# Will this change to a Trainium2 kernel pass its check?

The kernel runs 3 model parts in a row (pe, gru, lumina) on the 8 cores of one Trainium2 chip. It is written with Tile and Bass and kept as a source tree under src/, which a build step joins into one file. The check builds it, runs it in the instruction-level simulator with the race detector on, and compares the outputs with a reference. The source before the change passes.

## The change

~~~diff
--- a/src/gru/section.py
+++ b/src/gru/section.py
@@ -36,8 +36,8 @@
             if step + 1 < c.STEPS:
                 drive.share(nc, a, t, s, step + 1, 1)
                 down_e(nc, a, t, s, e, 7)
-                warm(nc, a, t, 0 if step < 2 else 4)
             recur.turn_state(nc, a, t, k, s, step, "on")
+            warm(nc, a, t, 2 if step < 4 else 0)
         out.last(nc, a, t, s)
         s.dn.wait(nc.sync, 1)
         tk |= l_load.gate_up(nc, t, ins, stream)
--- a/src/pe/attention.py
+++ b/src/pe/attention.py
@@ -6,22 +6,28 @@
 AX = mybir.AxisListType
 BLOCKS = (512, 768, 1024, 0, 256)
 Q, PER = 256, 5
-PAIRS = (0, 4, 6)
+PAIRS = (6, 4, 0)
 AB = ("A", "B")
 FLOOR, UNSAFE = 2.0**-60, 2.0**-58
 def head(h):
     return slice(64 * h, 64 * h + 64)
+def pair_of(n):
+    if n < PER:
+        return (0, 4)[n % 2], n - 2
+    return PAIRS[(n - PER) % 3], n - 3 if n > PER else -1
 def scores(nc, a, t, s, n):
-    b, pair = n // PER, PAIRS[n % 3]
-    s.ex.wait(nc.tensor, n - 2)
+    b, (pair, before) = n // PER, pair_of(n)
+    s.ex.wait(nc.tensor, before + 1)
     if n == 0:
+        s.ro.wait(nc.tensor, 10)
+        s.nq.wait(nc.tensor, 2)
+        s.fr.wait(nc.tensor, 3)
+        s.ht.wait(nc.tensor, 10)
+    if n == 1:
+        s.t1.wait(nc.tensor, 5)
+    if n == PER:
         s.ro.wait(nc.tensor, 12)
         s.nq.wait(nc.tensor, 3)
-        s.ht.wait(nc.tensor, 10)
-        s.fr.wait(nc.tensor, 3)
-    if n == 1:
-        s.t1.wait(nc.tensor, 6)
-    if n == 2:
         s.vv.wait(nc.tensor, 5)
     q = slice(BLOCKS[b], BLOCKS[b] + Q)
     for kt in range(2):
@@ -33,14 +39,15 @@
     s.kb.wait(nc.scalar, 5)
     s.st2.wait(nc.scalar, n + 1)
     s.po.wait(nc.scalar, n - 2)
-    s.ex.up(nc.scalar.activation(t["PT"][:, n % 3, :], a.bank(PAIRS[n % 3], 1024), AF.Exp, bias=t["ksm"][:, 7:8], scale=c.SCALE))
+    s.ex.up(nc.scalar.activation(t["PT"][:, n % 3, :], a.bank(pair_of(n)[0], 1024), AF.Exp, bias=t["ksm"][:, 7:8], scale=c.SCALE))
 def weigh(nc, a, t, s, n):
     b = n // PER
     s.ex.wait(nc.tensor, n + 1)
     if n % PER == 0:
         s.nd.wait(nc.tensor, 2 * b - 2)
-        s.vv.wait(nc.tensor, 5)
         s.nk.wait(nc.tensor, 3)
+        s.nq.wait(nc.tensor, 3 if b else 0)
+    s.vv.wait(nc.tensor, 5 if n == PER - 1 else 4)
     for kt in range(2):
         j = 2 * (n % PER) + kt
         for h in range(2):
@@ -79,11 +86,12 @@
     s.fm.up(v.tensor_reduce(out=t["fm"][0:1, 6:7], in_=row, axis=AX.X, op=ALU.min))
     s.fm.wait(v, 7)
     s.fm.up(v.tensor_scalar(t["flag"][:, :], t["fm"][0:1, 6:7], UNSAFE, None, ALU.is_le))
-def programs(nc, a, t, k, s):
+def programs(nc, a, t, k, s, late):
     steps = PER * len(BLOCKS)
     for n in range(2):
         scores(nc, a, t, s, n)
     for n in range(steps):
+        late(n)
         if n + 2 < steps:
             scores(nc, a, t, s, n + 2)
         exponentials(nc, a, t, s, n)
--- a/src/pe/front.py
+++ b/src/pe/front.py
@@ -4,28 +4,22 @@
 from src.pe import attention, ln_a, load, proj, qkv
 from src.pe import config as c
 PE = """H12 T0 H3 T1 H2 B K0 T2 Q0 V0 T3 V1 x0 y0 c0 c1 c2 T4 c3 c4 c5 T5 K1 Q1 T6 k0 q0 T7 k1 V2 x1 T8 q1 y1 V3 T9
-        K2 V4 k2 Q2 x2 q2 y2"""
-ACT = "T0 W T1 B K0 T2 Q0 D0 V0 T3 V1 D1 c0 c1 c2 T4 y0 c3 c4 c5 T5 K1 Q1 T6 T7 V2 T8 y1 V3 T9 K2 V4 Q2 y2"
+        K2 x2 k2"""
+ACT = "T0 W T1 B K0 T2 Q0 D0 V0 T3 V1 D1 c0 c1 c2 T4 y0 c3 c4 c5 T5 K1 Q1 T6 T7 V2 T8 y1 V3 T9 K2"
 DVE = """S0 G0 S1 N0 G1 A W S2 N1 G2 S3 N2 G3 S4 N3 G4 F0 x0 y0 S5 N4 G5 X0 S6 N5 G6 S7 N6 G7 S8 N7 G8 S9 N8 G9 F1 x1 y1
-         k0 q0 N9 X1 k1 q1 x2 k2 X2 Z y2 q2"""
+         k0 q0 N9 X1 k1 q1 x2 X2 Z k2"""
+LATE = (("V4", "V4", ""), ("Q2", "Q2", "y2"), ("y2 q2", "y2", "q2"))
 UNIT = {"K": lambda g: 2 * g, "Q": lambda g: 2 * g + 1}
 NORM = {"x": "K", "y": "Q"}
 def steps(order):
     for step in order.split():
         yield step[0], int(step[1:] or 0)
 def section(tc, a, t, k, ins, stream):
-    nc = tc.nc
+    nc, tk = tc.nc, {}
     s = Sems(tc, "pf", own="ws fin", pe="bm tr ct pj rt nr pv st2 po fl", act="be ht cd cs qb nq vv ex",
              dve="fr vec st ag hr t1 qc ro sq nk kb cl fm rc nd kl", pool="ve rs wo")
-    done = {}
-    a.used.clear()
-    with tc.tile_critical(name="pe_front", done=done):
-        tk = load.first(nc, t, ins, stream)
-        nc.scalar.preload_act_table_set("natural_log_exp_and_others")
-        tk |= load.second(nc, t, ins, stream, tk)
-        for i in range(c.TILES):
-            ln_a.rstd(nc, t, k, s, i)
-        for op, i in steps(PE):
+    def pe(order):
+        for op, i in steps(order):
             if op == "T":
                 ln_a.transpose(nc, a, t, k, s, i)
             elif op == "B":
@@ -42,7 +36,8 @@
                 qkv.project(nc, a, t, s, UNIT[op](i))
             else:
                 qkv.rotate(nc, a, t, k, s, UNIT[op.upper()](i))
-        for op, i in steps(ACT):
+    def act(order):
+        for op, i in steps(order):
             if op == "D":
                 qkv.duplicate(nc, t, s, stream, tk, i)
             elif op == "W":
@@ -59,7 +54,8 @@
                 qkv.store_norms(nc, a, t, s, 2 * i + 1)
             else:
                 qkv.add_bias(nc, a, t, s, UNIT[op](i))
-        for op, i in steps(DVE):
+    def dve(order):
+        for op, i in steps(order):
             if op == "S":
                 ln_a.stats(nc, t, s, stream, tk, i)
             elif op == "G":
@@ -80,11 +76,25 @@
                 ln_a.scale_weights(nc, t, s, stream, tk, nc.vector, range(3, 8))
             else:
                 qkv.combine(nc, a, t, s, UNIT[op.upper()](i))
-        attention.programs(nc, a, t, k, s)
+    def late(n):
+        for engine, order in zip((pe, act, dve), LATE[n] if n < len(LATE) else ()):
+            engine(order)
+    done = {}
+    a.used.clear()
+    with tc.tile_critical(name="pe_front", done=done):
+        tk.update(load.first(nc, t, ins, stream))
+        nc.scalar.preload_act_table_set("natural_log_exp_and_others")
+        tk.update(load.second(nc, t, ins, stream, tk))
+        for i in range(c.TILES):
+            ln_a.rstd(nc, t, k, s, i)
+        pe(PE)
+        act(ACT)
+        dve(DVE)
+        attention.programs(nc, a, t, k, s, late)
         s.vv.wait(nc.sync, 5)
         s.ro.wait(nc.sync, 12)
         tk["w_down"] = load.down(nc, t, ins, stream, 1)
-        tk |= l_load.modulation(nc, t, ins, stream)
+        tk.update(l_load.modulation(nc, t, ins, stream))
         proj.fold_scale(nc, t, s, stream, tk)
         close(nc, a, s, done, "dve act pe pool")
     return tk
--- a/src/pe/qkv.py
+++ b/src/pe/qkv.py
@@ -3,6 +3,8 @@
 from src.pe import config as c
 AF = mybir.ActivationFunctionType
 ALU = mybir.AluOpType
+def turn_bank(m):
+    return 7 if m == 5 else 4 + m % 2
 def unit(m):
     at, n = c.GROUPS[m // 2]
     return (0 if m % 2 else 1), at, n, ("QA", "QB") if m % 2 else ("KA", "KB")
@@ -53,14 +55,14 @@
     s.qb.wait(nc.tensor, m + 1)
     s.cs.wait(nc.tensor, 6)
     s.t1.wait(nc.tensor, m - 1)
-    s.rt.up(nc.tensor.matmul(a.bank(4 + m % 2, n), lhsT=k.rot, rhs=t["qk0"][:, col, at : at + n], start=True, stop=True))
+    s.rt.up(nc.tensor.matmul(a.bank(turn_bank(m), n), lhsT=k.rot, rhs=t["qk0"][:, col, at : at + n], start=True, stop=True))
 def combine(nc, a, t, s, m):
     col, at, n, names = unit(m)
     cols = slice(at, at + n)
     q, tmp = t["qk0"][:, col, cols], t["rope_tmp"][:, m % 2, 0:n]
     s.cs.wait(nc.vector, 6)
     s.rt.wait(nc.vector, m + 1)
-    s.t1.up(nc.vector.tensor_tensor(out=tmp, in0=a.bank(4 + m % 2, n), in1=t["sinT"][:, cols], op=ALU.mult))
+    s.t1.up(nc.vector.tensor_tensor(out=tmp, in0=a.bank(turn_bank(m), n), in1=t["sinT"][:, cols], op=ALU.mult))
     s.qc.up(nc.vector.tensor_tensor(out=q, in0=q, in1=t["cosT"][:, cols], op=ALU.mult))
     s.qc.wait(nc.vector, m + 1)
     for h, name in enumerate(names):
~~~

## Review

The change moves the last Q unit and the V4 projection into the attention loop and remaps score banks. This read is to find out how src/pe/attention.py orders scores, exponentials and weighing before the change.

~~~text
$ cat -n src/pe/attention.py | sed -n '1,80p'
1	from concourse import mybir
2	from src.common import attend
3	from src.pe import config as c
4	AF = mybir.ActivationFunctionType
5	ALU = mybir.AluOpType
6	AX = mybir.AxisListType
7	BLOCKS = (512, 768, 1024, 0, 256)
8	Q, PER = 256, 5
9	PAIRS = (0, 4, 6)
10	AB = ("A", "B")
11	FLOOR, UNSAFE = 2.0**-60, 2.0**-58
12	def head(h):
13	    return slice(64 * h, 64 * h + 64)
14	def scores(nc, a, t, s, n):
15	    b, pair = n // PER, PAIRS[n % 3]
16	    s.ex.wait(nc.tensor, n - 2)
17	    if n == 0:
18	        s.ro.wait(nc.tensor, 12)
19	        s.nq.wait(nc.tensor, 3)
20	        s.ht.wait(nc.tensor, 10)
21	        s.fr.wait(nc.tensor, 3)
22	    if n == 1:
23	        s.t1.wait(nc.tensor, 6)
24	    if n == 2:
25	        s.vv.wait(nc.tensor, 5)
26	    q = slice(BLOCKS[b], BLOCKS[b] + Q)
27	    for kt in range(2):
28	        j = 2 * (n % PER) + kt
29	        for h, x in enumerate(AB):
30	            last = nc.tensor.matmul(a.bank(pair + h, Q, at=Q * kt), lhsT=t["K" + x][:, 128 * j : 128 * j + 128], rhs=t["Q" + x][:, q], start=True, stop=True)
31	    s.st2.up(last)
32	def exponentials(nc, a, t, s, n):
33	    s.kb.wait(nc.scalar, 5)
34	    s.st2.wait(nc.scalar, n + 1)
35	    s.po.wait(nc.scalar, n - 2)
36	    s.ex.up(nc.scalar.activation(t["PT"][:, n % 3, :], a.bank(PAIRS[n % 3], 1024), AF.Exp, bias=t["ksm"][:, 7:8], scale=c.SCALE))
37	def weigh(nc, a, t, s, n):
38	    b = n // PER
39	    s.ex.wait(nc.tensor, n + 1)
40	    if n % PER == 0:
41	        s.nd.wait(nc.tensor, 2 * b - 2)
42	        s.vv.wait(nc.tensor, 5)
43	        s.nk.wait(nc.tensor, 3)
44	    for kt in range(2):
45	        j = 2 * (n % PER) + kt
46	        for h in range(2):
47	            last = nc.tensor.matmul(a.bank(2 + b % 2, Q, at=Q * h), lhsT=t["V"][:, j, 64 * h : 64 * h + 128], rhs=t["PT"][:, n % 3, 512 * h + Q * kt : 512 * h + Q * kt + Q],
48	                                    start=j == 0 and h == 0, stop=j == c.TILES - 1, skip_group_check=True)
49	    s.po.up(last)
50	def slots(t, b, h):
51	    at = BLOCKS[b]
52	    if at < c.FIRST:
53	        return t["send_e"][head(h), at // 64 : at // 64 + 4, :], lambda x: x.rearrange("p (r i) -> p r i", r=4)
54	    step = (at - c.FIRST) // 128
55	    out = t["send_g"][head(h), :, :].rearrange("p r (t i) -> p t r i", t=6)[:, step : step + 2, :, :]
56	    return out, lambda x: x.rearrange("p (t r i) -> p t r i", t=2, r=8)
57	def divide(nc, a, t, s, b):
58	    v, bank = nc.vector, 2 + b % 2
59	    s.po.wait(v, PER * b + PER)
60	    cl, rc = t["cl"][:, b % 2, :], t["rc"][:, b % 2, :]
61	    for h in range(2):
62	        s.cl.up(v.tensor_scalar(cl[head(h)], a.bank(bank, Q, rows=head(1 - h), at=Q * h), FLOOR, None, ALU.max))
63	    s.cl.wait(v, 2 * b + 2)
64	    s.fm.up(v.tensor_reduce(out=t["fm"][:, b : b + 1], in_=cl, axis=AX.X, op=ALU.min))
65	    s.rc.up(v.reciprocal(rc, cl))
66	    s.rc.wait(v, b + 1)
67	    for h in range(2):
68	        out, cut = slots(t, b, h)
69	        s.nd.up(attend.weigh(nc, out, cut(a.bank(bank, Q, rows=head(h), at=Q * h)), cut(rc[head(h)])))
70	def report(nc, a, t, k, s):
71	    v = nc.vector
72	    s.fm.wait(v, 5)
73	    s.fm.up(v.tensor_reduce(out=t["fm"][:, 5:6], in_=t["fm"][:, 0:5], axis=AX.X, op=ALU.min))
74	    s.fm.wait(nc.tensor, 6)
75	    s.ex.wait(nc.tensor, PER * len(BLOCKS))
76	    row = a.bank(0, 128, rows=slice(0, 1))
77	    s.fl.up(nc.tensor.matmul(row, lhsT=t["fm"][:, 5:6], rhs=k.ident32[:, :], start=True, stop=True))
78	    s.fl.wait(v, 1)
79	    s.fm.up(v.tensor_reduce(out=t["fm"][0:1, 6:7], in_=row, axis=AX.X, op=ALU.min))
80	    s.fm.wait(v, 7)
~~~

Of src/pe/qkv.py, only the parts in the diff have been printed so far. This read is to find out which banks, tiles and semaphores src/pe/qkv.py uses for K and Q units and rotation.

~~~text
$ cat -n src/pe/qkv.py | sed -n '1,80p'
1	from concourse import mybir
2	from src.common import rope
3	from src.pe import config as c
4	AF = mybir.ActivationFunctionType
5	ALU = mybir.AluOpType
6	def unit(m):
7	    at, n = c.GROUPS[m // 2]
8	    return (0 if m % 2 else 1), at, n, ("QA", "QB") if m % 2 else ("KA", "KB")
9	def frame(nc, t, s, part):
10	    for name, half in ((("QA", 64), ("QB", 0)), (("KA", 64), ("KB", 0)))[part]:
11	        last = nc.vector.memset(t[name][half : half + 64, :], 0.0)
12	    s.fr.up(last)
13	    if part:
14	        s.fr.wait(nc.vector, 2)
15	        for name, row in (("KA", 64), ("KB", 0)):
16	            last = nc.vector.memset(t[name][row : row + 1, :], 1.0)
17	        s.fr.up(last)
18	def duplicate(nc, t, s, stream, tk, j):
19	    for ticket in tk["cs"][3 * j : 3 * j + 3]:
20	        stream.need(nc.scalar, ticket)
21	    for h in range(2):
22	        s.cd.up(rope.duplicate(nc, t["csrow"], t["csdup"], c.TILES, j, h))
23	def block(x):
24	    return x // 3, *((0, 4, 0), (512, 4, 4), (1024, 2, 8))[x % 3]
25	def table_block(nc, a, t, k, s, x):
26	    j, at, w, tile = block(x)
27	    s.cd.wait(nc.tensor, 2 * j + 2)
28	    s.cs.wait(nc.tensor, x - 1)
29	    for n in range(w):
30	        last = rope.transpose(nc, t["csdup"], j, tile + n, w, n, k.ident, a.bank(4 + x % 2, 128 * w))
31	    s.ct.up(last)
32	def store_block(nc, a, t, s, x):
33	    j, at, w, _ = block(x)
34	    s.ct.wait(nc.scalar, x + 1)
35	    s.cs.up(nc.scalar.copy(t[("cosT", "sinT")[j]][:, at : at + 128 * w], a.bank(4 + x % 2, 128 * w)))
36	def project(nc, a, t, s, m):
37	    col, at, n, _ = unit(m)
38	    s.ws.wait(nc.tensor, 8)
39	    s.ht.wait(nc.tensor, (at + n) // 128)
40	    s.nk.wait(nc.tensor, (m - 2) // 2 + 1 if m > 1 and m % 2 == 0 else 0)
41	    s.nq.wait(nc.tensor, (m - 2) // 2 + 1 if m > 1 and m % 2 else 0)
42	    ps = a.bank(2 + m % 2, n)
43	    for ch in range(c.K):
44	        last = nc.tensor.matmul(ps, lhsT=t["wqkv"][:, col, ch, :], rhs=t["hT"][:, ch, at : at + n], start=ch == 0, stop=ch == c.K - 1)
45	    s.pj.up(last)
46	def add_bias(nc, a, t, s, m):
47	    col, at, n, _ = unit(m)
48	    s.be.wait(nc.scalar, 2)
49	    s.pj.wait(nc.scalar, m + 1)
50	    s.qb.up(nc.scalar.activation(t["qk0"][:, col, at : at + n], a.bank(2 + m % 2, n), AF.Identity, bias=t["beff"][:, col : col + 1]))
51	def rotate(nc, a, t, k, s, m):
52	    col, at, n, _ = unit(m)
53	    s.qb.wait(nc.tensor, m + 1)
54	    s.cs.wait(nc.tensor, 6)
55	    s.t1.wait(nc.tensor, m - 1)
56	    s.rt.up(nc.tensor.matmul(a.bank(4 + m % 2, n), lhsT=k.rot, rhs=t["qk0"][:, col, at : at + n], start=True, stop=True))
57	def combine(nc, a, t, s, m):
58	    col, at, n, names = unit(m)
59	    cols = slice(at, at + n)
60	    q, tmp = t["qk0"][:, col, cols], t["rope_tmp"][:, m % 2, 0:n]
61	    s.cs.wait(nc.vector, 6)
62	    s.rt.wait(nc.vector, m + 1)
63	    s.t1.up(nc.vector.tensor_tensor(out=tmp, in0=a.bank(4 + m % 2, n), in1=t["sinT"][:, cols], op=ALU.mult))
64	    s.qc.up(nc.vector.tensor_tensor(out=q, in0=q, in1=t["cosT"][:, cols], op=ALU.mult))
65	    s.qc.wait(nc.vector, m + 1)
66	    for h, name in enumerate(names):
67	        rows = slice(64 * h, 64 * h + 64)
68	        s.ro.up(nc.vector.tensor_tensor(out=t[name][rows, cols], in0=q[rows], in1=tmp[rows], op=ALU.add))
69	MARGIN = 1 + 1 / 64
70	def square(nc, t, s, m):
71	    col, at, n, _ = unit(m)
72	    q = t["qk0"][:, col, at : at + n]
73	    s.qb.wait(nc.vector, m + 1)
74	    s.nr.wait(nc.vector, m - 1)
75	    s.sq.up(nc.vector.tensor_tensor(out=t[f"sq{m % 2}"][:, 0:n], in0=q, in1=q, op=ALU.mult))
76	def norms(nc, a, t, k, s, m):
77	    col, _, n, _ = unit(m)
78	    s.sq.wait(nc.tensor, m + 1)
79	    rhs = t[f"sq{m % 2}"][:, 0:n]
80	    if col:
~~~

Of src/pe/front.py, only the parts in the diff have been printed so far. This read is to find out the dispatch of step letters to functions in src/pe/front.py before the change.

~~~text
$ cat -n src/pe/front.py | sed -n '1,80p'
1	from src.common.sems import Sems, close
2	from src.common.warm import warm
3	from src.lumina import load as l_load
4	from src.pe import attention, ln_a, load, proj, qkv
5	from src.pe import config as c
6	PE = """H12 T0 H3 T1 H2 B K0 T2 Q0 V0 T3 V1 x0 y0 c0 c1 c2 T4 c3 c4 c5 T5 K1 Q1 T6 k0 q0 T7 k1 V2 x1 T8 q1 y1 V3 T9
7	        K2 V4 k2 Q2 x2 q2 y2"""
8	ACT = "T0 W T1 B K0 T2 Q0 D0 V0 T3 V1 D1 c0 c1 c2 T4 y0 c3 c4 c5 T5 K1 Q1 T6 T7 V2 T8 y1 V3 T9 K2 V4 Q2 y2"
9	DVE = """S0 G0 S1 N0 G1 A W S2 N1 G2 S3 N2 G3 S4 N3 G4 F0 x0 y0 S5 N4 G5 X0 S6 N5 G6 S7 N6 G7 S8 N7 G8 S9 N8 G9 F1 x1 y1
10	         k0 q0 N9 X1 k1 q1 x2 k2 X2 Z y2 q2"""
11	UNIT = {"K": lambda g: 2 * g, "Q": lambda g: 2 * g + 1}
12	NORM = {"x": "K", "y": "Q"}
13	def steps(order):
14	    for step in order.split():
15	        yield step[0], int(step[1:] or 0)
16	def section(tc, a, t, k, ins, stream):
17	    nc = tc.nc
18	    s = Sems(tc, "pf", own="ws fin", pe="bm tr ct pj rt nr pv st2 po fl", act="be ht cd cs qb nq vv ex",
19	             dve="fr vec st ag hr t1 qc ro sq nk kb cl fm rc nd kl", pool="ve rs wo")
20	    done = {}
21	    a.used.clear()
22	    with tc.tile_critical(name="pe_front", done=done):
23	        tk = load.first(nc, t, ins, stream)
24	        nc.scalar.preload_act_table_set("natural_log_exp_and_others")
25	        tk |= load.second(nc, t, ins, stream, tk)
26	        for i in range(c.TILES):
27	            ln_a.rstd(nc, t, k, s, i)
28	        for op, i in steps(PE):
29	            if op == "T":
30	                ln_a.transpose(nc, a, t, k, s, i)
31	            elif op == "B":
32	                ln_a.biases(nc, a, t, s, stream, tk)
33	            elif op == "H":
34	                warm(nc, a, t, i, 7)
35	            elif op in "xy":
36	                qkv.norms(nc, a, t, k, s, UNIT[NORM[op]](i))
37	            elif op == "c":
38	                qkv.table_block(nc, a, t, k, s, i)
39	            elif op == "V":
40	                qkv.values(nc, a, t, s, i)
41	            elif op in "KQ":
42	                qkv.project(nc, a, t, s, UNIT[op](i))
43	            else:
44	                qkv.rotate(nc, a, t, k, s, UNIT[op.upper()](i))
45	        for op, i in steps(ACT):
46	            if op == "D":
47	                qkv.duplicate(nc, t, s, stream, tk, i)
48	            elif op == "W":
49	                ln_a.scale_weights(nc, t, s, stream, tk, nc.scalar, range(3))
50	            elif op == "T":
51	                ln_a.evacuate(nc, a, t, s, i)
52	            elif op == "B":
53	                ln_a.store_biases(nc, a, t, s, stream, tk)
54	            elif op == "c":
55	                qkv.store_block(nc, a, t, s, i)
56	            elif op == "V":
57	                qkv.store_values(nc, a, t, s, i)
58	            elif op == "y":
59	                qkv.store_norms(nc, a, t, s, 2 * i + 1)
60	            else:
61	                qkv.add_bias(nc, a, t, s, UNIT[op](i))
62	        for op, i in steps(DVE):
63	            if op == "S":
64	                ln_a.stats(nc, t, s, stream, tk, i)
65	            elif op == "G":
66	                ln_a.aggregate(nc, t, s, i)
67	            elif op == "N":
68	                ln_a.normalize(nc, t, s, i)
69	            elif op in "xy":
70	                qkv.square(nc, t, s, UNIT[NORM[op]](i))
71	            elif op == "X":
72	                qkv.store_norms(nc, a, t, s, 2 * i)
73	            elif op == "F":
74	                qkv.frame(nc, t, s, i)
75	            elif op == "Z":
76	                qkv.key_bound(nc, t, s)
77	            elif op == "A":
78	                ln_a.gain(nc, t, s, stream, tk)
79	            elif op == "W":
80	                ln_a.scale_weights(nc, t, s, stream, tk, nc.vector, range(3, 8))
~~~

Lines 14-49 of attention.py gave scores, exponentials and weigh; lines 36-68 of qkv.py gave project in bank 2+m%2, rotate in 4+m%2. This read is to find out the banks and semaphores of norms, store_norms, values, store_values and key_bound.

~~~text
$ cat -n src/pe/qkv.py | sed -n '69,148p'
69	MARGIN = 1 + 1 / 64
70	def square(nc, t, s, m):
71	    col, at, n, _ = unit(m)
72	    q = t["qk0"][:, col, at : at + n]
73	    s.qb.wait(nc.vector, m + 1)
74	    s.nr.wait(nc.vector, m - 1)
75	    s.sq.up(nc.vector.tensor_tensor(out=t[f"sq{m % 2}"][:, 0:n], in0=q, in1=q, op=ALU.mult))
76	def norms(nc, a, t, k, s, m):
77	    col, _, n, _ = unit(m)
78	    s.sq.wait(nc.tensor, m + 1)
79	    rhs = t[f"sq{m % 2}"][:, 0:n]
80	    if col:
81	        last = nc.tensor.matmul(a.bank(2 + m % 2, n), lhsT=k.head_mean, rhs=rhs, start=True, stop=True)
82	    else:
83	        for h in range(2):
84	            row = slice(64 - 64 * h, 65 - 64 * h)
85	            last = nc.tensor.matmul(a.bank(2 + m % 2, n, rows=row), lhsT=k.head_mean[:, 64 * h : 64 * h + 1], rhs=rhs, start=True, stop=True)
86	    s.nr.up(last)
87	def store_norms(nc, a, t, s, m):
88	    col, at, n, names = unit(m)
89	    if col:
90	        s.nr.wait(nc.vector, m + 1)
91	        s.nk.up(nc.vector.tensor_reduce(out=t["ksm"][:, m // 2 : m // 2 + 1], in_=a.bank(2 + m % 2, n), axis=mybir.AxisListType.X, op=ALU.max))
92	    else:
93	        s.nr.wait(nc.scalar, m + 1)
94	        s.fr.wait(nc.scalar, 1)
95	        for h, name in enumerate(names):
96	            row = slice(64 - 64 * h, 65 - 64 * h)
97	            last = nc.scalar.activation(t[name][row, at : at + n], a.bank(2 + m % 2, n, rows=row), AF.Copy, scale=-c.HEAD / 2 * MARGIN)
98	        s.nq.up(last)
99	def key_bound(nc, t, s):
100	    v, x = nc.vector, t["ksm"]
101	    s.nk.wait(v, 3)
102	    s.kb.up(v.tensor_reduce(out=x[:, 4:5], in_=x[:, 0:3], axis=mybir.AxisListType.X, op=ALU.max))
103	    s.kb.wait(v, 1)
104	    for h in range(2):
105	        s.kb.up(v.tensor_copy(x[64 * h : 64 * h + 64, 5:6], x[64 - 64 * h : 128 - 64 * h, 4:5]))
106	    s.kb.wait(v, 3)
107	    s.kb.up(v.tensor_tensor(out=x[:, 6:7], in0=x[:, 4:5], in1=x[:, 5:6], op=ALU.max))
108	    s.kb.wait(v, 4)
109	    s.kb.up(v.tensor_scalar(x[:, 7:8], x[:, 6:7], -c.SCALE * c.HEAD / 2 * MARGIN, None, ALU.mult))
110	def values(nc, a, t, s, v):
111	    s.ws.wait(nc.tensor, 8)
112	    s.ht.wait(nc.tensor, 2 * v + 2)
113	    s.be.wait(nc.tensor, 3)
114	    s.vv.wait(nc.tensor, v - 1)
115	    for i in range(2):
116	        ps = a.bank(6 + v % 2, 128, at=128 * i)
117	        for ch in range(c.K):
118	            nc.tensor.matmul(ps, lhsT=t["hT"][:, ch, 128 * (2 * v + i) : 128 * (2 * v + i) + 128], rhs=t["wqkv"][:, 2, ch, :], start=ch == 0, stop=False)
119	        last = nc.tensor.matmul(ps, lhsT=t["ones"][0:1, :], rhs=t["bvrow"][:, :], start=False, stop=True)
120	    s.pv.up(last)
121	def store_values(nc, a, t, s, v):
122	    s.pv.wait(nc.scalar, v + 1)
123	    out = t["V"][:, 2 * v : 2 * v + 2, :].rearrange("p n (x d) -> p n x d", x=3)[:, :, 0::2, :]
124	    s.vv.up(nc.scalar.copy(out, a.bank(6 + v % 2, 256).rearrange("p (n x d) -> p n x d", n=2, x=2)))
~~~

Lines 1-80 of attention.py were shown up to the report. This read is to find out the order of scores, exponentials, weigh, divide and report in programs.

~~~text
$ cat -n src/pe/attention.py | sed -n '80,120p'
80	    s.fm.wait(v, 7)
81	    s.fm.up(v.tensor_scalar(t["flag"][:, :], t["fm"][0:1, 6:7], UNSAFE, None, ALU.is_le))
82	def programs(nc, a, t, k, s):
83	    steps = PER * len(BLOCKS)
84	    for n in range(2):
85	        scores(nc, a, t, s, n)
86	    for n in range(steps):
87	        if n + 2 < steps:
88	            scores(nc, a, t, s, n + 2)
89	        exponentials(nc, a, t, s, n)
90	        weigh(nc, a, t, s, n)
91	        if n % PER == PER - 1:
92	            divide(nc, a, t, s, n // PER)
93	            if n // PER == 1:
94	                k.late(nc, s)
95	    report(nc, a, t, k, s)
~~~

The unit function reads c.GROUPS from src/pe/config.py. This read is to find out the values of GROUPS, TILES, K, FIRST and the other constants.

~~~text
$ cat -n src/pe/config.py | sed -n '1,60p'
1	ROWS, D, HEADS, HEAD, HIDDEN = 1280, 1024, 16, 64, 4096
2	TILES = ROWS // 128
3	K = D // 128
4	EPS = 1e-5
5	SCALE = 0.125
6	FIRST = 512
7	G, E = 96, 64
8	STEPS, SEQ = 6, 16
9	GROUPS = ((0, 256), (256, 512), (768, 512))
~~~

The change also edits the warm call in the loop of src/gru/section.py. This read is to find out what that loop does before and after recur.turn_state.

~~~text
$ cat -n src/gru/section.py | sed -n '1,60p'
1	from src.common.sems import Sems, close
2	from src.common.warm import warm
3	from src.gru import config as c
4	from src.gru import drive, load, out, recur
5	from src.lumina import ln
6	from src.lumina import load as l_load
7	from src.pe import mlp
8	def section(tc, a, t, k, ins, stream, tk, every):
9	    nc = tc.nc
10	    s = Sems(tc, "g", own="ho fin", pe="yt pb pt pr pz pn pe pl dn fm ht", act="r z n hl da", dve="xt dv h t1 t2 zh om on hm yp yl ye fy y st fi fo hr",
11	             pool="kp rs rv rp")
12	    done = {}
13	    a.used.clear()
14	    with tc.tile_critical(name="gru", done=done):
15	        tk["gxl"] = load.last_rows(nc, t, stream)
16	        e = iter(range(mlp.M))
17	        down_e(nc, a, t, s, e, 8)
18	        drive.first_state(nc, a, t, k, s, stream, tk)
19	        for half in range(2):
20	            drive.transpose_rows(nc, a, t, k, s, half)
21	        down_e(nc, a, t, s, e, 4)
22	        for b in range(6):
23	            drive.all_rows(nc, a, t, s, stream, tk, b)
24	        down_e(nc, a, t, s, e, 6)
25	        for gate in (0, 2, 1):
26	            drive.share(nc, a, t, s, 0, gate)
27	        for step in range(c.STEPS):
28	            for gate in (0, 2, 1):
29	                recur.state_share(nc, a, t, s, stream, tk, step, gate)
30	            if step + 1 < c.STEPS:
31	                drive.share(nc, a, t, s, step + 1, 0)
32	                drive.share(nc, a, t, s, step + 1, 2)
33	            else:
34	                out.early(nc, a, t, s, stream, tk)
35	            recur.turn_state(nc, a, t, k, s, step, "zh")
36	            if step + 1 < c.STEPS:
37	                drive.share(nc, a, t, s, step + 1, 1)
38	                down_e(nc, a, t, s, e, 7)
39	                warm(nc, a, t, 0 if step < 2 else 4)
40	            recur.turn_state(nc, a, t, k, s, step, "on")
41	        out.last(nc, a, t, s)
42	        s.dn.wait(nc.sync, 1)
43	        tk |= l_load.gate_up(nc, t, ins, stream)
44	        s.dn.wait(nc.sync, 2)
45	        tk |= l_load.w_o(nc, t, ins, stream)
46	        tk |= l_load.rows(nc, t, every, stream)
47	        recur.store_rest(nc, a, t, s, 0)
48	        for b in (1, 3, 5):
49	            drive.store_all(nc, a, t, s, b)
50	        for step in range(c.STEPS):
51	            recur.gates(nc, a, t, s, step)
52	            recur.store_rest(nc, a, t, s, step + 1)
53	        for ticket in tk["gh0"]:
54	            stream.need(nc.vector, ticket)
55	        s.h.up(nc.vector.tensor_copy(t["gh"][:, :], t["gh0"][:, :]))
56	        recur.store_main(nc, a, t, s, 0)
57	        drive.store_rows(nc, a, t, s)
58	        for b in (0, 2, 4):
59	            drive.store_all(nc, a, t, s, b)
60	        for step in range(c.STEPS):
~~~

The qkv lines gave values bank 6+v%2, norms bank 2+m%2; section.py line 39 places warm before the final turn_state. Hazards to settle: shared banks, ex, ro, nq and t1 counts, warm's bank. How do wait and up in sems.py behave, especially with non-positive counts?

~~~text
$ cat -n src/common/sems.py | sed -n '1,70p'
1	ENGINES = {"pe": "tensor", "act": "scalar", "dve": "vector", "pool": "gpsimd"}
2	class Sem:
3	    def __init__(self, tc, name):
4	        self.sem = tc.alloc_semaphore(name)
5	        self.n = self.base = 0
6	        self.seen = {}
7	    def rebase(self):
8	        self.base = self.n
9	        return self
10	    def count(self):
11	        return self.n - self.base
12	    def up(self, inst, by=1):
13	        inst.then_inc(self.sem, by)
14	        self.n += by
15	        return self.count()
16	    def wait(self, engine, value):
17	        key = str(engine.engine)
18	        value += self.base
19	        if value > self.base and value > self.seen.get(key, 0):
20	            engine.wait_ge(self.sem, value)
21	            self.seen[key] = value
22	class Sems:
23	    banks = {}
24	    def __init__(self, tc, section, own="", **by_engine):
25	        for name in own.split():
26	            setattr(self, name, Sem(tc, f"{section}_{name}"))
27	        for engine, names in by_engine.items():
28	            bank = self.banks.setdefault((id(tc), engine), [])
29	            for i, name in enumerate(names.split()):
30	                if i == len(bank):
31	                    bank.append(Sem(tc, f"{engine}_{i}"))
32	                assert not hasattr(self, name), name
33	                setattr(self, name, bank[i].rebase())
34	def close(nc, a, s, done, engines, early=(), dram=()):
35	    for sem, names in early:
36	        done[(sem.sem, sem.n)] = a.whole(*names)
37	    for e in engines.split():
38	        s.fin.up(getattr(nc, ENGINES[e]).drain(fusable=True))
39	    done[(s.fin.sem, s.fin.n)] = a.touched(*[n for _, names in early for n in names]) + list(dram)
~~~

Lines 16-21 of sems.py showed that a non-positive count, or a count already seen by that engine in emission order, emits no wait. The warm hazard remains open; warm is imported from src.common.warm. Which bank, tile and wait does warm use?

~~~text
$ cat -n src/common/warm.py | sed -n '1,30p'
1	def warm(nc, a, t, n, bank=7, times=4):
2	    ones = t["ones"][:, :].unsqueeze(1).broadcast_to([128, times, 128])
3	    for _ in range(n):
4	        nc.tensor.matmul(a.bank(bank, 128 * times).rearrange("p (n c) -> p n c", n=times), lhsT=t["ones"][:, :], rhs=ones, start=True, stop=True)
~~~

Lines 1-4 of warm.py show that it multiplies the ones tile into bank 7 without any wait. section.py imports drive from src/gru and calls share before and inside the loop. Does bank 7 have readers in src/gru/drive.py, which semaphore orders such a read before share, and is it complete before step 0 ends?

~~~text
$ cat -n src/gru/drive.py | sed -n '1,70p'
1	from src.gru import config as c
2	R, Z, N = 0, 1, 2
3	BLOCK, BANKS = 384, (0, 1, 2, 3, 4, 7)
4	def rows(g):
5	    return slice(32 * g, 32 * g + 32)
6	def selectors(nc, t, k, s):
7	    s.se.up(nc.vector.memset(t["gsel"][:, :, :], 0.0))
8	    s.se.wait(nc.vector, 1)
9	    s.se.up(nc.vector.tensor_copy(t["gsel"][:, :, 0:16], k.ident[0:96, 0:96].rearrange("p (t i) -> p t i", t=c.STEPS)))
10	def transpose_rows(nc, a, t, k, s, half):
11	    for q in range(4) if half == 0 else range(4, 6):
12	        last = nc.tensor.transpose(a.bank_bf(5, 96, at=96 * q), t["y_g"][:, 128 * q : 128 * q + 128], k.ident[0:96, 0:96])
13	    s.yt.up(last)
14	def store_rows(nc, a, t, s):
15	    s.yt.wait(nc.vector, 2)
16	    s.xt.up(nc.vector.tensor_copy(t["gxT"][:, :, :].rearrange("p q i -> p (q i)"), a.bank_bf(5, 576)))
17	def all_rows(nc, a, t, s, stream, tk, b):
18	    pe = nc.tensor
19	    if b == 0:
20	        s.xt.wait(pe, 1)
21	        for ticket in tk["gb"] + tk["w_in"]:
22	            stream.need(pe, ticket)
23	    if b in (3, 4):
24	        s.hm.wait(pe, 1)
25	        s.hl.wait(pe, 2)
26	    at = BLOCK * b
27	    bias = t["gb_rz"][:, at : at + BLOCK] if b < 4 else t["gb_n"][:, at - 1536 : at - 1536 + BLOCK]
28	    out = a.bank(BANKS[b], BLOCK, rows=slice(0, 96))
29	    pe.matmul(out, lhsT=t["ones"][0:1, 0:96], rhs=bias, start=True, stop=False)
30	    for q in range(c.K):
31	        last = pe.matmul(out, lhsT=t["gxT"][:, q, :], rhs=t["w_in"][:, q, at : at + BLOCK], start=False, stop=q == c.K - 1)
32	    s.pb.up(last)
33	def driven(t, at, w):
34	    return t["gdrz"][:, at : at + w] if at < 1536 else t["gdn"][:, at - 1536 : at - 1536 + w]
35	def store_all(nc, a, t, s, b):
36	    src, out = a.bank(BANKS[b], BLOCK, rows=slice(0, 96)), driven(t, BLOCK * b, BLOCK)
37	    if b % 2:
38	        s.pb.wait(nc.scalar, b + 1)
39	        s.da.up(nc.scalar.copy(out, src))
40	    else:
41	        s.pb.wait(nc.vector, b + 1)
42	        s.dv.up(nc.vector.tensor_copy(out, src))
43	def share(nc, a, t, s, step, gate):
44	    pe = nc.tensor
45	    (s.r, s.z, s.t2)[gate].wait(pe, step)
46	    s.dv.wait(pe, gate + 1)
47	    s.da.wait(pe, gate + 1)
48	    for g in range(c.FOLD):
49	        pe.matmul(a.bank(gate, c.W, rows(g)), lhsT=t["gsel"][:, step, :], rhs=driven(t, c.D * gate + c.W * g, c.W), start=True, stop=gate == 2, skip_group_check=True)
50	def first_state(nc, a, t, k, s, stream, tk):
51	    for ticket in tk["gh0"]:
52	        stream.need(nc.tensor, ticket)
53	    s.h.wait(nc.tensor, 1)
54	    s.pt.up(turn(nc, a, t["gh0"], k, True, True))
55	def turn(nc, a, part, k, start, stop):
56	    nc.tensor.matmul(a.bank(3, 128), lhsT=part[:, 0:128], rhs=k.ident, start=start, stop=stop, skip_group_check=True)
57	    for half in range(2):
58	        last = nc.tensor.matmul(a.bank(4, 128, rows=slice(64 * half, 64 * half + 64)), lhsT=part[:, 128:192], rhs=k.ident, start=start, stop=stop, skip_group_check=True)
59	    return last
~~~

Line 3 of src/gru/drive.py lists bank 7 for the sixth block, and line 36 takes it as the source that line 39 copies. Lines 43-47 of drive.py wait for da 3 before the loop, so bank 7's block is read before any warm. Where are PT, sq1, qk0, wqkv, hT, rope_tmp, sinT and bvrow placed?

~~~text
$ grep -rnE '\bPT\b|sq1|qk0|wqkv|hT\b|rope_tmp|sinT|bvrow|csdup|w_down|send_e|send_g' src
src/main.py:6:    return cols | vecs | {"gru_h0": (MESH, None), "lumina_w_down": (MESH, None)}
src/pe/mlp.py:27:        stream.need(nc.tensor, tk["w_down"][m // 4])
src/pe/mlp.py:28:        last = nc.tensor.matmul(a.bank(2 + n, rows=slice(0, 96)), lhsT=t["hid"][:, m, 0:96], rhs=t["w_down"][:, m, 512 * n : 512 * n + 512], start=i == 0, stop=i == M - 1)
src/pe/mlp.py:33:        last = nc.tensor.matmul(a.bank(6, rows=slice(64 * n, 64 * n + 64)), lhsT=t["hid"][:, m, 96:160], rhs=t["w_down"][:, m, 512 * n : 512 * n + 512], start=i == 0, stop=i == M - 1)
src/pe/front.py:86:        tk["w_down"] = load.down(nc, t, ins, stream, 1)
src/pe/attention_true_max.py:34:        p = t["PT"][:, n % 3, :]
src/pe/plan.py:4:    "hT": ("A", 20480, (128, 8, 1280), BF),
src/pe/plan.py:6:    "wqkv": ("A", 47104, (128, 3, 8, 128), BF),
src/pe/plan.py:10:    "qk0": ("A", 57344, (128, 2, 1280), BF),
src/pe/plan.py:12:    "w_down": ("A", 0, (128, 32, 1024), BF),
src/pe/plan.py:16:    "csdup": ("D", 19456, (128, 2, 10, 128), BF),
src/pe/plan.py:30:    "sinT": ("D", 6656, (128, 1280), BF),
src/pe/plan.py:36:    "bvrow": ("D", 18176, (1, 128), BF),
src/pe/plan.py:39:    "sq1": ("D", 26624, (128, 512), BF),
src/pe/plan.py:40:    "rope_tmp": ("D", 32768, (128, 2, 512), BF),
src/pe/plan.py:41:    "PT": ("D", 19456, (128, 3, 1024), BF),
src/pe/plan.py:45:    "send_g": ("D", 34816, (128, 8, 96), BF),
src/pe/plan.py:46:    "send_e": ("D", 36352, (128, 8, 64), BF),
src/pe/ln_a.py:28:    s.be.up(nc.scalar.copy(t["bvrow"][:, :], a.bank(1, 128, rows=slice(0, 1), at=64)))
src/pe/ln_a.py:34:        out, w, g = t["wqkv"][:, :, ch, :], t["wraw"][:, :, ch, :], t["gain"][:, ch : ch + 1]
src/pe/ln_a.py:65:    s.ht.up(nc.scalar.copy(t["hT"][:, :, 128 * i : 128 * i + 128], ps))
src/pe/attention.py:36:    s.ex.up(nc.scalar.activation(t["PT"][:, n % 3, :], a.bank(PAIRS[n % 3], 1024), AF.Exp, bias=t["ksm"][:, 7:8], scale=c.SCALE))
src/pe/attention.py:47:            last = nc.tensor.matmul(a.bank(2 + b % 2, Q, at=Q * h), lhsT=t["V"][:, j, 64 * h : 64 * h + 128], rhs=t["PT"][:, n % 3, 512 * h + Q * kt : 512 * h + Q * kt + Q],
src/pe/attention.py:53:        return t["send_e"][head(h), at // 64 : at // 64 + 4, :], lambda x: x.rearrange("p (r i) -> p r i", r=4)
src/pe/attention.py:55:    out = t["send_g"][head(h), :, :].rearrange("p r (t i) -> p t r i", t=6)[:, step : step + 2, :, :]
src/pe/back.py:48:        tk["w_down"] = load.down(nc, t, ins, stream, 0) + tk["w_down"]
src/pe/load.py:45:    w = ins["pe_w_down"].rearrange("(c p) n -> p c n", p=128)
src/pe/load.py:46:    return [stream.load(nc.sync, t["w_down"][:, 4 * m : 4 * m + 4, :], w[:, 4 * m : 4 * m + 4, :]) for m in range(4 * part, 4 * part + 4)]
src/pe/qkv.py:22:        s.cd.up(rope.duplicate(nc, t["csrow"], t["csdup"], c.TILES, j, h))
src/pe/qkv.py:30:        last = rope.transpose(nc, t["csdup"], j, tile + n, w, n, k.ident, a.bank(4 + x % 2, 128 * w))
src/pe/qkv.py:35:    s.cs.up(nc.scalar.copy(t[("cosT", "sinT")[j]][:, at : at + 128 * w], a.bank(4 + x % 2, 128 * w)))
src/pe/qkv.py:44:        last = nc.tensor.matmul(ps, lhsT=t["wqkv"][:, col, ch, :], rhs=t["hT"][:, ch, at : at + n], start=ch == 0, stop=ch == c.K - 1)
src/pe/qkv.py:50:    s.qb.up(nc.scalar.activation(t["qk0"][:, col, at : at + n], a.bank(2 + m % 2, n), AF.Identity, bias=t["beff"][:, col : col + 1]))
src/pe/qkv.py:56:    s.rt.up(nc.tensor.matmul(a.bank(4 + m % 2, n), lhsT=k.rot, rhs=t["qk0"][:, col, at : at + n], start=True, stop=True))
src/pe/qkv.py:60:    q, tmp = t["qk0"][:, col, cols], t["rope_tmp"][:, m % 2, 0:n]
src/pe/qkv.py:63:    s.t1.up(nc.vector.tensor_tensor(out=tmp, in0=a.bank(4 + m % 2, n), in1=t["sinT"][:, cols], op=ALU.mult))
src/pe/qkv.py:72:    q = t["qk0"][:, col, at : at + n]
src/pe/qkv.py:118:            nc.tensor.matmul(ps, lhsT=t["hT"][:, ch, 128 * (2 * v + i) : 128 * (2 * v + i) + 128], rhs=t["wqkv"][:, 2, ch, :], start=ch == 0, stop=False)
src/pe/qkv.py:119:        last = nc.tensor.matmul(ps, lhsT=t["ones"][0:1, :], rhs=t["bvrow"][:, :], start=False, stop=True)
src/gru/recur.py:18:            last = pe.matmul(out, lhsT=t["ghT"][:, step, q, :], rhs=t["w_back"][:, q, at + c.W * g : at + c.W * g + c.W],
(57 lines in all)
~~~

Line 41 of plan.py puts PT at D 19456, and line 39 puts sq1 at D 26624. Which tiles of plan.py share bytes with PT, cl, rc, fm or the send tiles?

~~~text
$ cat -n src/pe/plan.py | sed -n '1,75p'
1	from src.common.arena import BF, F32, I32
2	PLAN = {
3	    "x": ("A", 0, (128, 10, 1024), BF),
4	    "hT": ("A", 20480, (128, 8, 1280), BF),
5	    "wraw": ("A", 40960, (128, 3, 8, 128), BF),
6	    "wqkv": ("A", 47104, (128, 3, 8, 128), BF),
7	    "hrow0": ("A", 53248, (128, 1024), BF),
8	    "hrow1": ("A", 55296, (128, 1024), BF),
9	    "hrow2": ("D", 30720, (128, 1024), BF),
10	    "qk0": ("A", 57344, (128, 2, 1280), BF),
11	    "csrow": ("A", 62464, (128, 2, 10, 32), BF),
12	    "w_down": ("A", 0, (128, 32, 1024), BF),
13	    "w_up0": ("B", 0, (128, 8, 2048), BF),
14	    "w_up1": ("B", 32768, (128, 8, 2048), BF),
15	    "w_o": ("C", 0, (128, 8, 1024), BF),
16	    "csdup": ("D", 19456, (128, 2, 10, 128), BF),
17	    "vec": ("D", 3136, (128, 48), F32),
18	    "gain": ("D", 3328, (128, 8), F32),
19	    "bqk": ("D", 3872, (128, 2), BF),
20	    "gb_a": ("D", 3424, (128, 2, 8), BF),
21	    "mv": ("D", 3456, (128, 16, 2), F32),
22	    "rs": ("D", 3584, (128, 16), F32),
23	    "beff": ("D", 3648, (128, 4), F32),
24	    "raw": ("D", 3680, (128, 2, 12), F32),
25	    "ksm": ("D", 3776, (128, 8), F32),
26	    "fm": ("D", 3808, (128, 8), F32),
27	    "flag": ("D", 3840, (1, 1), I32),
28	    "fmx": ("D", 2912, (128, 2, 3), F32),
29	    "cosT": ("D", 4096, (128, 1280), BF),
30	    "sinT": ("D", 6656, (128, 1280), BF),
31	    "QA": ("D", 9216, (128, 1280), BF),
32	    "QB": ("D", 11776, (128, 1280), BF),
33	    "KA": ("D", 28160, (128, 1280), BF),
34	    "KB": ("D", 61440, (128, 1280), BF),
35	    "V": ("D", 14336, (128, 10, 192), BF),
36	    "bvrow": ("D", 18176, (1, 128), BF),
37	    "bvraw": ("D", 18432, (1, 128), BF),
38	    "sq0": ("D", 25600, (128, 512), BF),
39	    "sq1": ("D", 26624, (128, 512), BF),
40	    "rope_tmp": ("D", 32768, (128, 2, 512), BF),
41	    "PT": ("D", 19456, (128, 3, 1024), BF),
42	    "nmx": ("D", 27648, (128, 10, 2), BF),
43	    "rc": ("D", 30720, (128, 2, 256), F32),
44	    "cl": ("D", 32768, (128, 2, 256), F32),
45	    "send_g": ("D", 34816, (128, 8, 96), BF),
46	    "send_e": ("D", 36352, (128, 8, 64), BF),
47	    "recv_g": ("D", 37376, (128, 8, 96), BF),
48	    "recv_e": ("D", 38912, (128, 8, 64), BF),
49	    "xo_g": ("D", 39936, (96, 1024), BF),
50	    "xo_e": ("D", 41984, (128, 512), BF),
51	    "bc_g": ("D", 43008, (128, 4, 1024), BF),
52	    "bc_e": ("D", 51200, (128, 4, 512), BF),
53	    "xb_g": ("D", 55296, (96, 1024), F32),
54	    "xb_e": ("D", 59392, (128, 512), F32),
55	    "h2T": ("D", 61440, (128, 8, 160), BF),
56	    "ones": ("D", 64000, (128, 128), BF),
57	    "vrow": ("D", 64256, (48, 128), BF),
58	    "hid": ("D", 4096, (128, 32, 160), BF),
59	    "bb_g": ("D", 19456, (96, 1024), F32),
60	    "bb_e": ("D", 23552, (128, 512), F32),
61	    "h2_g": ("D", 25600, (96, 1024), BF),
62	    "h2_e": ("D", 27648, (128, 512), BF),
63	    "y_g": ("D", 28672, (96, 1024), BF),
64	    "y_e": ("D", 30720, (128, 512), BF),
65	}
~~~

In plan.py, PT spans D 19456 to 19456+3*1024*2=25600, where sq0 begins, and cl shares rope_tmp at 32768 on the vector engine. modulation's target tiles were not traced. Does the changed kernel pass?

## Verdict

1. V4, Q2, y2 and q2 move into the attention loop. Score banks change, q2 rotates in bank 7, and GRU warm moves.
2. Score banks: before, ex n-2 fixed each reuse; now pair_of names the bank's previous user, and scores waits ex before+1. Step 5 takes bank 6 under vv 5 (V4 read) and bank 7 under ro 12. That vector add follows t1 and its qc wait (qkv.py 63-68).
3. Bank 7 for q2: the wait vv 4 in weigh(0) precedes it, covering V3's read. Bank 3: Q2 waits nq 2, y2 waits sq 6, weigh(5) waits nq 3. Bank 4: score 1 waits t1 5.
4. Operands: block 0 reads Q columns 512-768, group 1, complete at ro 10 and nq 2; K is complete at ro 10. Score 5 waits ro 12 and nq 3. V tiles 8 and 9 wait vv 5.
5. Memory: PT ends at 25600 where sq0 starts; cl over rope_tmp waits po 5, which comes behind ro 12; w_down waits vv 5 and ro 12.
6. Greatest risk, deadlock: tensor issues V4, Q2, y2 before the score that needs the exp behind their scalar stores; vector q2 needs rt 6, issued before score 5. No cycle.
7. Warm: share waits da 3 before step 0; step 5 warms 0.
8. Open, likely harmless: modulation's target tiles.

Forecast: passes.

## The check

~~~text
tile_stack_pe_gru_lumina.py: 47 modules, 2103 lines
Relative error of output 0 in the simulator: 3.132e-03
Relative error of output 1 in the simulator: 4.552e-03
Relative error of output 2 in the simulator: 4.995e-03
1 passed
~~~

## What the pass rests on

The check passed with relative errors up to 4.995e-03. Score 5 is the first to reuse bank 7 and to read Q group 2, under ro 12. How does the changed attention.py print that block of waits, and does another vector count stand beside it?

~~~text
$ cat -n src/pe/attention.py | sed -n '12,58p'
12	def head(h):
13	    return slice(64 * h, 64 * h + 64)
14	def pair_of(n):
15	    if n < PER:
16	        return (0, 4)[n % 2], n - 2
17	    return PAIRS[(n - PER) % 3], n - 3 if n > PER else -1
18	def scores(nc, a, t, s, n):
19	    b, (pair, before) = n // PER, pair_of(n)
20	    s.ex.wait(nc.tensor, before + 1)
21	    if n == 0:
22	        s.ro.wait(nc.tensor, 10)
23	        s.nq.wait(nc.tensor, 2)
24	        s.fr.wait(nc.tensor, 3)
25	        s.ht.wait(nc.tensor, 10)
26	    if n == 1:
27	        s.t1.wait(nc.tensor, 5)
28	    if n == PER:
29	        s.ro.wait(nc.tensor, 12)
30	        s.nq.wait(nc.tensor, 3)
31	        s.vv.wait(nc.tensor, 5)
32	    q = slice(BLOCKS[b], BLOCKS[b] + Q)
33	    for kt in range(2):
34	        j = 2 * (n % PER) + kt
35	        for h, x in enumerate(AB):
36	            last = nc.tensor.matmul(a.bank(pair + h, Q, at=Q * kt), lhsT=t["K" + x][:, 128 * j : 128 * j + 128], rhs=t["Q" + x][:, q], start=True, stop=True)
37	    s.st2.up(last)
38	def exponentials(nc, a, t, s, n):
39	    s.kb.wait(nc.scalar, 5)
40	    s.st2.wait(nc.scalar, n + 1)
41	    s.po.wait(nc.scalar, n - 2)
42	    s.ex.up(nc.scalar.activation(t["PT"][:, n % 3, :], a.bank(pair_of(n)[0], 1024), AF.Exp, bias=t["ksm"][:, 7:8], scale=c.SCALE))
43	def weigh(nc, a, t, s, n):
44	    b = n // PER
45	    s.ex.wait(nc.tensor, n + 1)
46	    if n % PER == 0:
47	        s.nd.wait(nc.tensor, 2 * b - 2)
48	        s.nk.wait(nc.tensor, 3)
49	        s.nq.wait(nc.tensor, 3 if b else 0)
50	    s.vv.wait(nc.tensor, 5 if n == PER - 1 else 4)
51	    for kt in range(2):
52	        j = 2 * (n % PER) + kt
53	        for h in range(2):
54	            last = nc.tensor.matmul(a.bank(2 + b % 2, Q, at=Q * h), lhsT=t["V"][:, j, 64 * h : 64 * h + 128], rhs=t["PT"][:, n % 3, 512 * h + Q * kt : 512 * h + Q * kt + Q],
55	                                    start=j == 0 and h == 0, stop=j == c.TILES - 1, skip_group_check=True)
56	    s.po.up(last)
57	def slots(t, b, h):
58	    at = BLOCKS[b]
~~~

Line 29 of attention.py is the wait on ro 12 at step 5, beside nq 3 and vv 5, which count scalar-engine stores and not the vector engine's q2. Without line 29, does the run report a race between score 5 and the q2 combine?

Line 29 of src/pe/attention.py holds score 5 until the vector engine has combined q2. It guards two things: bank 7, which the t1 multiplication of q2 reads and score 5 overwrites, and columns 768 to 1280 of QA and QB, which the q2 addition writes and score 5 reads from 768. The waits on nq 3 and vv 5 order the scalar engine alone, so without line 29 nothing seen orders the tensor engine behind that combine, and the race detector should stop the run.

~~~diff
--- a/src/pe/attention.py
+++ b/src/pe/attention.py
@@ -26,7 +26,6 @@
     if n == 1:
         s.t1.wait(nc.tensor, 5)
     if n == PER:
-        s.ro.wait(nc.tensor, 12)
         s.nq.wait(nc.tensor, 3)
         s.vv.wait(nc.tensor, 5)
     q = slice(BLOCKS[b], BLOCKS[b] + Q)
~~~

Data race: the race detector should report score 5's matmul on the tensor engine against the vector engine's q2 combine, on bank 7 or on QA or QB, likely in every worker that reaches it.

~~~text
tile_stack_pe_gru_lumina.py: 47 modules, 2102 lines
E   concourse.bass_interp.WorkerRaceCondition: Worker process crashed during simulation: 1 (exit code 1), 2 (exit code 1), 3 (exit code 1), 4 (exit code 1), 5 (exit code 1), 6 (exit code 1), 7 (exit code 1), 8 (exit code 1)
E   Worker 1 raised bass_rust.RaceCondition: Single-core race (core 0)
E   READ(timed_kernel/QA_136) without proper synchronization with prior op WRITE(timed_kernel/QA_136) which is DVE instruction #100, but this READ is only synchronized with DVE instructions through #97.
E   Prior Instruction I-1029 : DVE TensorTensor wait:S[dve_6]>=6 out=[dt.bfloat16@timed_kernel/QA_136_set+768:[[1280, 64], [1, 512]]] in=[dt.bfloat16@timed_kernel/qk0_115_set+768:[[2560, 64], [1, 512]], dt.bfloat16@timed_kernel/rope_tmp_145_set+512:[[1024, 64], [1, 512]]] op=AluOpType.add  update:S[dve_7]++1 layer=timed_kernel
E   Current Instruction I-1044 :  PE Matmult wait:S[act_6]>=5 out=[dt.float32@banks67_set:[[1024, 128], [1, 256]]] in=[dt.bfloat16@timed_kernel/QA_136_set+768:[[1280, 128], [1, 256]], dt.bfloat16@timed_kernel/KA_138_set:[[1280, 128], [1, 128]]] start_tensor_calc=True stop_tensor_calc=True tile_size=(128, 128) tile_position=(0, 0)  layer=timed_kernel
E   Prior WRITE AP: PhysicalAccessPattern(ap=[[1280, 64], [1, 512]], offset=768, dtype=dt.bfloat16, dynamic_ap_info=None, memref='timed_kernel/QA_136', memsetref='timed_kernel/QA_136_set', shape_register=None, bass_ap=None)
E   Current READ AP: PhysicalAccessPattern(ap=[[1280, 128], [1, 256]], offset=768, dtype=dt.bfloat16, dynamic_ap_info=None, memref='timed_kernel/QA_136', memsetref='timed_kernel/QA_136_set', shape_register=None, bass_ap=None)
E   Shadow view of prior WRITE:571
E   Shadow view of current READ:588
E   Prior Instruction Traceback:
E     File "test_sim_stack_pe_gru_lumina.py", line 1161, in test_tile_stack_pe_gru_lumina
E       _rtest()
E     File "test_sim_stack_pe_gru_lumina.py", line 867, in test_tile_stack_pe_gru_lumina
E       _ret = tile_stack_pe_gru_lumina_kernel(tc, ins, outs)
E     File "src/main.py:8, in tile_stack_pe_gru_lumina_kernel
E       schedule__run(tc, ins, outs)
E     File "src/schedule.py:35, in schedule__run
E       tk = common_exchange__scatter(tc, [(t["recv_g"][:, :, :], t["send_g"][:, :, :]), (t["recv_e"][:, :, :], t["send_e"][:, :, :])], body=before_mix)
E     File "src/common/exchange.py:6, in common_exchange__scatter
E       made = body()
E     File "src/schedule.py:30, in before_mix
E       tk = pe_front__section(tc, a, t, k, ins, stream)
E     File "src/pe/front.py:93, in pe_front__section
E       pe_attention__programs(nc, a, t, k, s, late)
E     File "src/pe/attention.py:93, in pe_attention__programs
E       late(n)
E     File "src/pe/front.py:81, in late
E       engine(order)
E     File "src/pe/front.py:78, in dve
E       pe_qkv__combine(nc, a, t, s, pe_front__UNIT[op.upper()](i))
E     File "src/pe/qkv.py:70, in pe_qkv__combine
E       s.ro.up(nc.vector.tensor_tensor(out=t[name][rows, cols], in0=q[rows], in1=tmp[rows], op=pe_qkv__ALU.add))
E   Current Instruction Traceback:
E     File "test_sim_stack_pe_gru_lumina.py", line 1161, in test_tile_stack_pe_gru_lumina
E       _rtest()
E     File "test_sim_stack_pe_gru_lumina.py", line 867, in test_tile_stack_pe_gru_lumina
E       _ret = tile_stack_pe_gru_lumina_kernel(tc, ins, outs)
E     File "src/main.py:8, in tile_stack_pe_gru_lumina_kernel
E       schedule__run(tc, ins, outs)
E     File "src/schedule.py:35, in schedule__run
...
E     File "src/pe/attention.py:35, in pe_attention__scores
E       last = nc.tensor.matmul(a.bank(pair + h, pe_attention__Q, at=pe_attention__Q * kt), lhsT=t["K" + x][:, 128 * j : 128 * j + 128], rhs=t["Q" + x][:, q], start=True, stop=True)
E   caused by RuntimeError: in instruction I-1044: OpDebugInfo(OpDebugInfoData { op_name: None, tensorizer_id: None, filename: Some("tile_stack_pe_gru_lumina.py"), lineno: Some(1323), bass_funcname: Some("pe_attention__scores"), kernel_name: Some("test_tile_stack_pe_gru_lumina:timed_kernel"), 
E   (The other workers' errors are in this exception's `raised`, and on stderr.)
1 failed
~~~

## Why

LATE in src/pe/front.py moves V4, Q2, y2 and q2 into the attention loop. In src/pe/attention.py the first score now waits for ro 10, and score 5, the first to read Q columns from 768, waits for ro 12, nq 3 and vv 5; this version passed. With the ro 12 line removed, the run ended in RaceCondition: worker 1 reported the tensor engine's matmul reading QA at 768 without synchronization with the vector engine's add in qkv.combine, although the wait for vv 5 (act_6>=5) remained. The runs do not isolate bank 7, the other score banks, the nq and vv waits, or the moved warm calls.

In both passing versions the tensor engine waits for ro 12 before its first score on Q columns from 768; the changed version without that wait failed.

Read before the verdict: src/pe/attention.py:1-80, src/pe/qkv.py:1-80, src/pe/front.py:1-80, src/pe/qkv.py:69-148, src/pe/attention.py:80-120, src/pe/config.py:1-60, src/gru/section.py:1-60, src/common/sems.py:1-70, src/common/warm.py:1-30, src/gru/drive.py:1-70, src/pe/plan.py:1-75.
